# Will this change to a Trainium2 kernel pass its check?

The kernel runs 3 model parts in a row (siglip, confl, internlm) on the 8 cores of one Trainium2 chip. It is written with Tile and Bass and kept as a source tree under src/, which a build step joins into one file. The check builds it, runs it in the instruction-level simulator with the race detector on, and compares the outputs with a reference. The source before the change passes.

## The change

~~~diff
--- a/src/common/plan.py
+++ b/src/common/plan.py
@@ -14,7 +14,7 @@
 def tables():
     yield chain(0, 2176, ("ident", [128, 128], BF), ("sel", [128, 2, 32], BF), ("gsum", [128, 128], F), ("selg", [4, 128], BF), ("perm", [128, 128], BF),
                 ("fold", [128, 32], F), ("ident32", [128, 128], F))
-    yield chain(2176, 11072, ("colS", [128, 18], BF), ("colC", [128, 96], BF), ("vecS", [128, 64], F), ("vecC", [128, 96], F), ("taps", [128, 15], F),
+    yield chain(2176, 11072, ("biasA", [128, 9], BF), ("gainA", [128, 9], F), ("colC", [128, 96], BF), ("vecS", [128, 64], F), ("vecC", [128, 96], F), ("taps", [128, 15], F),
                 ("brow", [4, 8, 288], BF), ("qkvb", [128, 6], F))
     yield chain(11072, 22528, ("xown", [128, 2, 288], F), ("xn0", [128, 288], BF), ("xn1", [128, 288], BF), ("tmp0", [128, 288], F), ("tmp1", [128, 288], F),
                 ("normO", [128, 2, 256], BF), ("hsend0", [128, 288], BF), ("hsend1", [128, 288], BF), ("st", [128, 2, 6], F),
--- a/src/common/sems.py
+++ b/src/common/sems.py
@@ -3,7 +3,7 @@
 con_pool con_dve col_act fin fin1 fin2 res_in vec_in2 vec_in3 n1_dve n1_pe n1_evd n1_act qk_pe qk_dve qk_act v_pe v_act v_dve res_pe res_act
 vec_in cst_dve cst_pool vec_pe vec_dve rot_pe rot_dve rot_act tab_pe tab_dve tab_act
 glu_pe glu_act glu_dve cv_pe cv_dve cv_tr cv_act
-sent kt_pe kt_act il_pe il_dve il_act fold_dve il_fold fold_pe fold_w hand_pe y_dve""".split()
+sent kt_pe kt_act il_pe il_dve il_act fold_dve il_fold fold_pe fold_w fold_k hand_pe y_dve""".split()
 HALVES = ["own_pe", "own_dve"]
 REMOTE = ["gat0", "gat1", "sct00", "sct01", "sct10", "sct11", "conv", "yout0", "yout1", "last", "free"]
 class Sems:
--- a/src/schedule.py
+++ b/src/schedule.py
@@ -22,7 +22,6 @@
     vectors.load(nc.scalar, vs, a["rowS"], s.vec_in)
     splan.load(nc, a, stream, ins)
     consts.make(nc, a, s)
-    entry.residual_load(nc, a, s, ins, nc.scalar.partition_id())
     splan.load_rest(nc, a, stream, ins)
     pid = nc.sync.partition_id()
     cplan.load(nc, a, stream, ins, pid)
@@ -35,7 +34,9 @@
     ps, loaded = a.f32(7, vs.w), (s.vec_in, 16 * len(vs.loads))
     vectors.columns(nc, a, vs, a["rowS"], ps, loaded, s.vec_pe, slice(0, 18))
     nc.scalar.wait_ge(s.vec_pe, 1)
-    nc.scalar.copy(a["colS"][:, :], ps[:, 0:18]).then_inc(s.col_act, 1)
+    nc.scalar.copy(a["biasA"][:, :], ps[:, 0:9])
+    nc.scalar.copy(a["gainA"][:, :], ps[:, 9:18]).then_inc(s.col_act, 1)
+    entry.residual_load(nc, a, s, ins, nc.scalar.partition_id())
     nc.tensor.wait_ge(s.col_act, 1)
     vectors.columns(nc, a, vs, a["rowS"], ps, loaded, s.vec_pe, slice(18, None))
 def later_loads(nc, a, s, stream, ins):
--- a/src/siglip/entry.py
+++ b/src/siglip/entry.py
@@ -44,6 +44,7 @@
         nc.scalar.dma_start(out=a["x64"][16 * t : 16 * t + 16, :], in_=ins["siglip_x"][bass.ds(pid * 16 + 128 * t, 16), :]).then_inc(s.res_in, 16)
 def residual(nc, a, s):
     nc.tensor.wait_ge(s.res_in, 64)
+    nc.tensor.wait_ge(s.qk_act, 2)
     for h in range(2):
         ps, r = a.f32(5 + h, W), slice(32 * h, 32 * h + 32)
         for g in range(4):
--- a/src/siglip/layer.py
+++ b/src/siglip/layer.py
@@ -5,22 +5,25 @@
 ACT = mybir.ActivationFunctionType
 def start(nc, a, s, stream, rows, finish):
     qkv.fold(nc, a, s, stream)
-    entry.residual(nc, a, s)
     for pair in range(2):
         for j in range(2):
             entry.statistics(nc, a, 2 * pair + j, stream.at(plan.X0 + 2 * pair + j))
         entry.normalize(nc, a, s, pair)
         if pair == 0:
-            qkv.scale(nc, a, s)
+            qkv.scale(nc, a, s, 0)
         for j in range(2):
             entry.turn(nc, a, s, 2 * pair + j)
             entry.keep(nc, a, s, 2 * pair + j)
         if pair == 0:
+            qkv.scale_k(nc, a, s)
             finish()
             qkv.biases(nc, a, s, rows)
+        else:
+            qkv.scale(nc, a, s, 2)
         qkv.keys(nc, a, s, pair)
     qkv.keep(nc, a, s)
     qkv.values(nc, a, s)
+    entry.residual(nc, a, s)
 def mixes(nc, a, s, stream):
     q = lambda hd, t: a["qT"][0:DH, hd, t * 128 : t * 128 + 128]
     k = lambda hd: a["kT"][0:DH, hd, :]
@@ -33,6 +36,7 @@
     exchange.credit(nc, s, s.free, *(a[n][:] for n in ("recv0", "recv1", "hall0", "hall1")))
     nc.gpsimd.wait_ge(s.free, exchange.ARRIVE)
     nc.vector.wait_ge(s.res_act, 2)
+    nc.tensor.wait_ge(s.res_act, 2)
     vectors.spread(nc, a, (4, 7), a["brow"][:, 2:4, :], a["normS"], (stream.at(plan.GM), stream.at(plan.BM)), (s.tab_pe, 0), (s.tab_act, 0))
     nc.tensor.wait_ge(s.tab_act, 2)
     nc.vector.wait_ge(s.tab_act, 2)
--- a/src/siglip/qkv.py
+++ b/src/siglip/qkv.py
@@ -5,7 +5,7 @@
 ACT = mybir.ActivationFunctionType
 BANKS = (4, 7, 5, 6)
 def fold(nc, a, s, stream):
-    t, w, ps, bias = nc.tensor, a["sw_qkv"], a.f32(4, 6), a["colS"][:, 0:9]
+    t, w, ps, bias = nc.tensor, a["sw_qkv"], a.f32(4, 6), a["biasA"]
     t.wait_ge(s.col_act, 1)
     for i in range(3):
         t.wait_ge(*stream.at(plan.WQ + i))
@@ -14,12 +14,17 @@
             for c in range(K):
                 x = t.matmul(out, w[:, i, c, hd * DH : hd * DH + DH], bias[:, c : c + 1], start=c == 0, stop=c == K - 1, skip_group_check=True)
         x.then_inc(s.fold_pe, 1)
-def scale(nc, a, s):
-    w, gain = a["sw_qkv"], a["colS"][:, 9:18]
+def scale(nc, a, s, i):
+    w = a["sw_qkv"][:, i, :, :]
     nc.vector.wait_ge(s.col_act, 1)
-    for i in range(3):
-        nc.vector.wait_ge(s.fold_pe, i + 1)
-        nc.vector.tensor_tensor(w[:, i, :, :], w[:, i, :, :], gain.unsqueeze(2).broadcast_to([128, K, QKV]), ALU.mult).then_inc(s.fold_w, 1)
+    nc.vector.wait_ge(s.fold_pe, i + 1)
+    nc.vector.tensor_tensor(w, w, a["gainA"][:, :].unsqueeze(2).broadcast_to([128, K, QKV]), ALU.mult).then_inc(s.fold_w, 1)
+def scale_k(nc, a, s):
+    nc.scalar.wait_ge(s.fold_pe, 2)
+    for c in range(K):
+        w = a["sw_qkv"][:, 1, c, :]
+        x = nc.scalar.activation(w, w, ACT.Copy, scale=a["gainA"][:, c : c + 1])
+    x.then_inc(s.fold_k, 1)
 def biases(nc, a, s, rows):
     nc.vector.wait_ge(s.fold_pe, 3)
     nc.vector.tensor_tensor(a["qkvb"][0:DH, :], a.f32(4, 6)[0:DH, :], rows[0:DH, 0:6], ALU.add).then_inc(s.fold_dve, 1)
@@ -29,10 +34,9 @@
     t.wait_ge(s.n1_evd, 2 * h + 2)
     if not h:
         t.wait_ge(s.fold_dve, 1)
-        t.wait_ge(s.res_act, 2)
     for g in range(4):
         i, hd = g // 2, g % 2
-        t.wait_ge(s.fold_w, i + 1)
+        t.wait_ge(*((s.fold_w, 1), (s.fold_k, 1))[i])
         ps = a.f32(BANKS[g])[0:DH, h * 256 : h * 256 + 256]
         for c in range(K):
             x = t.matmul(ps, w[:, i, c, hd * DH : hd * DH + DH], h1[:, c, h * 256 : h * 256 + 256], start=c == 0, stop=c == K - 1, skip_group_check=True)
@@ -49,7 +53,7 @@
             nc.vector.tensor_scalar(a["qT"][0:DH, hd, :], ps, b, SCALE, ALU.add, ALU.mult).then_inc(s.qk_dve, 1)
 def values(nc, a, s):
     t, h1, w = nc.tensor, a["h1"], a["sw_qkv"]
-    t.wait_ge(s.fold_w, 3)
+    t.wait_ge(s.fold_w, 2)
     for u in range(4):
         ps = a.f32(u, QKV)
         for c in range(K):
~~~

## Review

The diff moves entry.residual behind qkv.values on the tensor queue, adds a tensor wait for qk_act at 2, and moves tensor's wait for res_act at 2 from keys to mixes. The question for this grep is which lines in src/ raise or await res_in, res_act, res_pe, qk_act, qk_dve, qk_pe, col_act and the fold semaphores, and who still reads colS.

~~~text
$ grep -rnE 'res_in|res_act|res_pe|qk_act|qk_dve|qk_pe|col_act|fold_w|fold_pe|fold_dve|colS|\bx64\b' src
src/schedule.py:38:    nc.scalar.copy(a["colS"][:, :], ps[:, 0:18]).then_inc(s.col_act, 1)
src/schedule.py:39:    nc.tensor.wait_ge(s.col_act, 1)
src/common/plan.py:17:    yield chain(2176, 11072, ("colS", [128, 18], BF), ("colC", [128, 96], BF), ("vecS", [128, 64], F), ("vecC", [128, 96], F), ("taps", [128, 15], F),
src/common/plan.py:25:                ("st1", [128, 4, 3, 6], F), ("mv1", [128, 4, 2], F), ("nx1", [128, 2, 2], F), ("nw1", [128, 2, 2, 2], F), ("x64", [64, 1152], BF))
src/common/sems.py:3:con_pool con_dve col_act fin fin1 fin2 res_in vec_in2 vec_in3 n1_dve n1_pe n1_evd n1_act qk_pe qk_dve qk_act v_pe v_act v_dve res_pe res_act
src/common/sems.py:6:sent kt_pe kt_act il_pe il_dve il_act fold_dve il_fold fold_pe fold_w hand_pe y_dve""".split()
src/siglip/layer.py:30:    for sem in (s.qk_dve, s.qk_act, s.v_act, s.v_dve):
src/siglip/layer.py:35:    nc.vector.wait_ge(s.res_act, 2)
src/siglip/qkv.py:8:    t, w, ps, bias = nc.tensor, a["sw_qkv"], a.f32(4, 6), a["colS"][:, 0:9]
src/siglip/qkv.py:9:    t.wait_ge(s.col_act, 1)
src/siglip/qkv.py:16:        x.then_inc(s.fold_pe, 1)
src/siglip/qkv.py:18:    w, gain = a["sw_qkv"], a["colS"][:, 9:18]
src/siglip/qkv.py:19:    nc.vector.wait_ge(s.col_act, 1)
src/siglip/qkv.py:21:        nc.vector.wait_ge(s.fold_pe, i + 1)
src/siglip/qkv.py:22:        nc.vector.tensor_tensor(w[:, i, :, :], w[:, i, :, :], gain.unsqueeze(2).broadcast_to([128, K, QKV]), ALU.mult).then_inc(s.fold_w, 1)
src/siglip/qkv.py:24:    nc.vector.wait_ge(s.fold_pe, 3)
src/siglip/qkv.py:25:    nc.vector.tensor_tensor(a["qkvb"][0:DH, :], a.f32(4, 6)[0:DH, :], rows[0:DH, 0:6], ALU.add).then_inc(s.fold_dve, 1)
src/siglip/qkv.py:31:        t.wait_ge(s.fold_dve, 1)
src/siglip/qkv.py:32:        t.wait_ge(s.res_act, 2)
src/siglip/qkv.py:35:        t.wait_ge(s.fold_w, i + 1)
src/siglip/qkv.py:39:        x.then_inc(s.qk_pe, 1)
src/siglip/qkv.py:45:            nc.scalar.wait_ge(s.qk_pe, 5 + g)
src/siglip/qkv.py:46:            nc.scalar.activation(a["kT"][0:DH, hd, :], ps, ACT.Identity, bias=b).then_inc(s.qk_act, 1)
src/siglip/qkv.py:48:            nc.vector.wait_ge(s.qk_pe, 5 + g)
src/siglip/qkv.py:49:            nc.vector.tensor_scalar(a["qT"][0:DH, hd, :], ps, b, SCALE, ALU.add, ALU.mult).then_inc(s.qk_dve, 1)
src/siglip/qkv.py:52:    t.wait_ge(s.fold_w, 3)
src/siglip/entry.py:44:        nc.scalar.dma_start(out=a["x64"][16 * t : 16 * t + 16, :], in_=ins["siglip_x"][bass.ds(pid * 16 + 128 * t, 16), :]).then_inc(s.res_in, 16)
src/siglip/entry.py:46:    nc.tensor.wait_ge(s.res_in, 64)
src/siglip/entry.py:50:            i = nc.tensor.matmul(ps[32 * g : 32 * g + 32, :], a["ident"][r, r], a["x64"][r, W * g : W * g + W], start=True, stop=True, skip_group_check=True)
src/siglip/entry.py:51:        i.then_inc(s.res_pe, 1)
src/siglip/entry.py:52:        nc.scalar.wait_ge(s.res_pe, h + 1)
src/siglip/entry.py:53:        nc.scalar.copy(a["xown"][:, h, 0:W], ps).then_inc(s.res_act, 1)
~~~

The grep listed the raisers and waiters: colS is read in src/siglip/qkv.py lines 8 and 18, which the diff changes, and qk_act is raised at line 46. From the qkv.py hunks, which banks do keys, keep and values use, and which readers empty them?

~~~text
$ cat -n src/siglip/qkv.py | sed -n '1,75p'
1	from concourse import mybir
2	from src.siglip import plan
3	from src.siglip.config import DH, HEADS, K, QKV, SCALE
4	ALU = mybir.AluOpType
5	ACT = mybir.ActivationFunctionType
6	BANKS = (4, 7, 5, 6)
7	def fold(nc, a, s, stream):
8	    t, w, ps, bias = nc.tensor, a["sw_qkv"], a.f32(4, 6), a["colS"][:, 0:9]
9	    t.wait_ge(s.col_act, 1)
10	    for i in range(3):
11	        t.wait_ge(*stream.at(plan.WQ + i))
12	        for hd in range(HEADS):
13	            out = ps[0:DH, 2 * i + hd : 2 * i + hd + 1]
14	            for c in range(K):
15	                x = t.matmul(out, w[:, i, c, hd * DH : hd * DH + DH], bias[:, c : c + 1], start=c == 0, stop=c == K - 1, skip_group_check=True)
16	        x.then_inc(s.fold_pe, 1)
17	def scale(nc, a, s):
18	    w, gain = a["sw_qkv"], a["colS"][:, 9:18]
19	    nc.vector.wait_ge(s.col_act, 1)
20	    for i in range(3):
21	        nc.vector.wait_ge(s.fold_pe, i + 1)
22	        nc.vector.tensor_tensor(w[:, i, :, :], w[:, i, :, :], gain.unsqueeze(2).broadcast_to([128, K, QKV]), ALU.mult).then_inc(s.fold_w, 1)
23	def biases(nc, a, s, rows):
24	    nc.vector.wait_ge(s.fold_pe, 3)
25	    nc.vector.tensor_tensor(a["qkvb"][0:DH, :], a.f32(4, 6)[0:DH, :], rows[0:DH, 0:6], ALU.add).then_inc(s.fold_dve, 1)
26	def keys(nc, a, s, h):
27	    t, h1, w = nc.tensor, a["h1"], a["sw_qkv"]
28	    t.wait_ge(s.n1_act, 2 * h + 2)
29	    t.wait_ge(s.n1_evd, 2 * h + 2)
30	    if not h:
31	        t.wait_ge(s.fold_dve, 1)
32	        t.wait_ge(s.res_act, 2)
33	    for g in range(4):
34	        i, hd = g // 2, g % 2
35	        t.wait_ge(s.fold_w, i + 1)
36	        ps = a.f32(BANKS[g])[0:DH, h * 256 : h * 256 + 256]
37	        for c in range(K):
38	            x = t.matmul(ps, w[:, i, c, hd * DH : hd * DH + DH], h1[:, c, h * 256 : h * 256 + 256], start=c == 0, stop=c == K - 1, skip_group_check=True)
39	        x.then_inc(s.qk_pe, 1)
40	def keep(nc, a, s):
41	    for g in range(4):
42	        i, hd = g // 2, g % 2
43	        ps, b = a.f32(BANKS[g])[0:DH, :], a["qkvb"][0:DH, g : g + 1]
44	        if i:
45	            nc.scalar.wait_ge(s.qk_pe, 5 + g)
46	            nc.scalar.activation(a["kT"][0:DH, hd, :], ps, ACT.Identity, bias=b).then_inc(s.qk_act, 1)
47	        else:
48	            nc.vector.wait_ge(s.qk_pe, 5 + g)
49	            nc.vector.tensor_scalar(a["qT"][0:DH, hd, :], ps, b, SCALE, ALU.add, ALU.mult).then_inc(s.qk_dve, 1)
50	def values(nc, a, s):
51	    t, h1, w = nc.tensor, a["h1"], a["sw_qkv"]
52	    t.wait_ge(s.fold_w, 3)
53	    for u in range(4):
54	        ps = a.f32(u, QKV)
55	        for c in range(K):
56	            x = t.matmul(ps, h1[:, c, u * 128 : u * 128 + 128], w[:, 2, c, :], start=c == 0, stop=c == K - 1)
57	        x.then_inc(s.v_pe, 1)
58	        eng, sem = ((nc.scalar, s.v_act), (nc.vector, s.v_dve))[u % 2]
59	        eng.wait_ge(s.v_pe, u + 1)
60	        (eng.tensor_copy if u % 2 else eng.copy)(a["V"][:, u, 0:QKV], ps).then_inc(sem, 1)
~~~

The grep placed residual at src/siglip/entry.py lines 45 to 53, with res_in awaited and res_act raised there. From that hunk, which banks does it fill?

~~~text
$ cat -n src/siglip/entry.py | sed -n '1,60p'
1	from concourse import bass, mybir
2	from src.common.rsqrt import rsqrt
3	from src.siglip import plan
4	from src.siglip.config import EPS, K, W
5	ALU = mybir.AluOpType
6	CUT = 5
7	def statistics(nc, a, t, loaded):
8	    v, x, st = nc.vector, a["xnat"][:, t, :], a["st1"][:, t, :, :]
9	    v.wait_ge(*loaded)
10	    for i in range(3):
11	        v.bn_stats(st[:, i, :], x[:, i * 384 : i * 384 + 384])
12	    v.drain()
13	    v.bn_aggr(a["mv1"][:, t, :], st)
14	def normalize(nc, a, s, pair):
15	    v, mv, nx = nc.vector, a["mv1"], a["nx1"][:, pair, :]
16	    v.drain()
17	    v.tensor_scalar(nx, mv[:, 2 * pair : 2 * pair + 2, 1], -1.0, -EPS, ALU.mult, ALU.add)
18	    r = rsqrt(v, nx, a["nw1"][:, pair, :, :])
19	    v.drain()
20	    for j in range(2):
21	        t = 2 * pair + j
22	        if pair:
23	            v.wait_ge(s.n1_pe, 2 * j + 2)
24	        v.tensor_scalar(a[f"xn1_{j}"][:, :], a["xnat"][:, t, :], mv[:, t, 0:1], r[:, j : j + 1], ALU.subtract, ALU.mult).then_inc(s.n1_dve, 1)
25	def turn(nc, a, s, t):
26	    p, xn = nc.tensor, a[f"xn1_{t % 2}"][:, :].rearrange("r (p c) -> r c p", c=K)
27	    p.wait_ge(s.n1_dve, t + 1)
28	    for first, last, b, sem in ((0, CUT, 0, s.n1_act), (CUT, K, 2, s.n1_evd)):
29	        if t > 1:
30	            p.wait_ge(sem, t - 1)
31	        for c in range(first, last):
32	            o = (c - first) * 128
33	            i = p.transpose(a.b16(b + t % 2)[:, o : o + 128], xn[:, c, :], a["ident"][:, :])
34	        i.then_inc(s.n1_pe, 1)
35	def keep(nc, a, s, t):
36	    out = a["h1"][:, :, t * 128 : t * 128 + 128]
37	    view = lambda b, n: a.b16(b + t % 2)[:, 0 : n * 128].rearrange("p (c t) -> p c t", c=n)
38	    nc.scalar.wait_ge(s.n1_pe, 2 * t + 1)
39	    nc.scalar.copy(out[:, 0:CUT, :], view(0, CUT)).then_inc(s.n1_act, 1)
40	    nc.vector.wait_ge(s.n1_pe, 2 * t + 2)
41	    nc.vector.tensor_copy(out[:, CUT:K, :], view(2, K - CUT)).then_inc(s.n1_evd, 1)
42	def residual_load(nc, a, s, ins, pid):
43	    for t in range(4):
44	        nc.scalar.dma_start(out=a["x64"][16 * t : 16 * t + 16, :], in_=ins["siglip_x"][bass.ds(pid * 16 + 128 * t, 16), :]).then_inc(s.res_in, 16)
45	def residual(nc, a, s):
46	    nc.tensor.wait_ge(s.res_in, 64)
47	    for h in range(2):
48	        ps, r = a.f32(5 + h, W), slice(32 * h, 32 * h + 32)
49	        for g in range(4):
50	            i = nc.tensor.matmul(ps[32 * g : 32 * g + 32, :], a["ident"][r, r], a["x64"][r, W * g : W * g + W], start=True, stop=True, skip_group_check=True)
51	        i.then_inc(s.res_pe, 1)
52	        nc.scalar.wait_ge(s.res_pe, h + 1)
53	        nc.scalar.copy(a["xown"][:, h, 0:W], ps).then_inc(s.res_act, 1)
~~~

In src/siglip/qkv.py keys and keep use banks 4, 7, 5 and 6, values uses banks 0 to 3, and src/siglip/entry.py line 48 fills banks 5 and 6. Open: reuse of those banks, a longer life of x64, order of the two copies under col_act, the new scalar work. From the schedule hunk, what precedes fold?

~~~text
$ cat -n src/schedule.py | sed -n '1,80p'
1	from concourse import mybir
2	from src.common import consts, outputs, own, plan, vectors
3	from src.common.arena import Arena
4	from src.common.sems import Sems
5	from src.common.stream import Stream
6	from src.common.warm import warm
7	from src.confl import attn, chain, conv, ff, tables
8	from src.confl import plan as cplan
9	from src.confl import qkv as cqkv
10	from src.internlm import keys, mix, scores, spread
11	from src.internlm import plan as iplan
12	from src.internlm import qkv as iqkv
13	from src.siglip import entry
14	from src.siglip import layer as siglip
15	from src.siglip import plan as splan
16	BF = mybir.dt.bfloat16
17	TAIL = "vC0 vC1 hI it1 it2 rot vN snew qb qI sT im isum iP iPb idiag iPT hall1 ident ident32 ics iw_qkv kTc xown recv0 sel selg brow st mv tot nw tmp0 normO gsum y1_0 y1_1"
18	LAST = "vN idiag iPT vC0 vC1 mixI iw_o part0 recv0 perm y1_1 sel y2"
19	LATER = "vC0 vC1 y2 mixI y1_0 hI it1 it2 rot vN snew qb qI sT im isum iP iPb idiag iPT".split()
20	def prologue(nc, a, s, stream, ins, vs, vc, vt):
21	    splan.vectors(vs, ins)
22	    vectors.load(nc.scalar, vs, a["rowS"], s.vec_in)
23	    splan.load(nc, a, stream, ins)
24	    consts.make(nc, a, s)
25	    entry.residual_load(nc, a, s, ins, nc.scalar.partition_id())
26	    splan.load_rest(nc, a, stream, ins)
27	    pid = nc.sync.partition_id()
28	    cplan.load(nc, a, stream, ins, pid)
29	    cplan.vectors(vc, vt, ins, pid)
30	    iplan.vectors(vc, ins)
31	    vectors.load(nc.sync, vt, a["rowT"], s.vec_in3)
32	    vectors.load_columns(nc.sync, vc, a["colC"], s.vec_in2)
33	    iplan.keys(nc, a, stream, ins, 0)
34	    nc.tensor.wait_ge(s.con_dve, 1)
35	    ps, loaded = a.f32(7, vs.w), (s.vec_in, 16 * len(vs.loads))
36	    vectors.columns(nc, a, vs, a["rowS"], ps, loaded, s.vec_pe, slice(0, 18))
37	    nc.scalar.wait_ge(s.vec_pe, 1)
38	    nc.scalar.copy(a["colS"][:, :], ps[:, 0:18]).then_inc(s.col_act, 1)
39	    nc.tensor.wait_ge(s.col_act, 1)
40	    vectors.columns(nc, a, vs, a["rowS"], ps, loaded, s.vec_pe, slice(18, None))
41	def later_loads(nc, a, s, stream, ins):
42	    nc.sync.wait_ge(s.gat[1], 48)
43	    nc.sync.wait_ge(s.vec_pe, 3)
44	    iplan.keys(nc, a, stream, ins, 1)
45	    iplan.weights(nc, a, stream, ins)
46	    iplan.last(nc, a, stream, ins)
47	def blocks(nc, a, s, stream, vs, vc, vt, full):
48	    S, C = (lambda n: a["vecS"][:, vs.col[n] :]), (lambda n: a["vecC"][:, vc.col[n] :])
49	    C1 = lambda n: C(n)[:, 0:1]
50	    key = lambda c: keys.chunk(nc, a, s, stream, c, (4, 7))
51	    got = lambda h, k, row, factor: chain.collect(nc, a, s, h, k, cplan.ROW[row][1], factor, stream.at(cplan.ROW[row][0]))
52	    take = lambda h: chain.handover(nc, a, s, h, 1, 288, stream.at(splan.BD))
53	    go = lambda h, k, n: chain.settle(nc, a, s, h, k, n)
54	    out = lambda h, k: own.launch(nc, a, s, h, k, 256)
55	    def finish():
56	        vectors.keep(nc, a.f32(7, vs.w), a["vecS"][:, 0 : vs.w], (s.vec_pe, 2), s.vec_dve)
57	        for eng in (nc.scalar, nc.vector, nc.tensor):
58	            eng.wait_ge(s.vec_dve, 1)
59	    siglip.start(nc, a, s, stream, S("b_q"), finish)
60	    siglip.mixes(nc, a, s, stream)
61	    nc.tensor.wait_ge(s.at_x, 4)
62	    key(0)
63	    up_bias = a["vecS"][:, vs.col["b_up"] : vs.col["b_up"] + 4], S("b_up_t")
64	    siglip.up(nc, a, s, stream, 0, up_bias, {})
65	    nc.tensor.wait_ge(s.kt_act, 2)
66	    vectors.columns(nc, a, vt, a["rowT"], a.f32(4, 15), (s.vec_in3, 16), s.vec_pe)
67	    vectors.keep(nc, a.f32(4, 15), a["taps"][:, :], (s.vec_pe, 3), s.vec_dve)
68	    vectors.keep(nc, a["colC"][:, 0 : vc.w], a["vecC"][:, 0 : vc.w], (s.vec_in2, 16 * len(vc.loads)), s.vec_dve)
69	    for eng in (nc.scalar, nc.vector, nc.tensor):
70	        eng.wait_ge(s.vec_dve, 3)
71	    tables.expand(nc, a, s, stream, a["taps"])
72	    siglip.down(nc, a, s, stream, 0, {})
73	    tables.turn(nc, a, s, stream)
74	    nc.vector.wait_ge(s.tab_act, 7)
75	    siglip.up(nc, a, s, stream, 1, up_bias, {3: lambda: take(0)})
76	    siglip.down(nc, a, s, stream, 1, {0: lambda: go(0, 1, 0), "last": lambda: out(0, 1)})
77	    up1 = lambda h, hooks: ff.up(nc, a, s, stream, h, "f1", 10 + 4 * h, 2, C("b_f1up"), cplan.F1UP, hooks)
78	    down1 = lambda h, hooks: ff.down(nc, a, s, stream, h, "f1", 10 + 4 * h, (24 + 4 * h, 18 + 4 * h, 6), cplan.F1DOWN, hooks)
79	    up1(0, {2: lambda: take(1)})
80	    down1(0, {0: lambda: go(1, 1, 0), "last": lambda: out(1, 1)})
~~~

src/siglip/entry.py lines 45 to 53 show that residual awaits res_in at 64, reads x64 and writes xown. From the layer hunk, which instructions follow residual?

~~~text
$ cat -n src/siglip/layer.py | sed -n '1,75p'
1	from concourse import mybir
2	from src.common import attention, exchange, mlp, own, vectors
3	from src.siglip import entry, plan, qkv
4	from src.siglip.config import D, DH, EPS, FF, K, W
5	ACT = mybir.ActivationFunctionType
6	def start(nc, a, s, stream, rows, finish):
7	    qkv.fold(nc, a, s, stream)
8	    entry.residual(nc, a, s)
9	    for pair in range(2):
10	        for j in range(2):
11	            entry.statistics(nc, a, 2 * pair + j, stream.at(plan.X0 + 2 * pair + j))
12	        entry.normalize(nc, a, s, pair)
13	        if pair == 0:
14	            qkv.scale(nc, a, s)
15	        for j in range(2):
16	            entry.turn(nc, a, s, 2 * pair + j)
17	            entry.keep(nc, a, s, 2 * pair + j)
18	        if pair == 0:
19	            finish()
20	            qkv.biases(nc, a, s, rows)
21	        qkv.keys(nc, a, s, pair)
22	    qkv.keep(nc, a, s)
23	    qkv.values(nc, a, s)
24	def mixes(nc, a, s, stream):
25	    q = lambda hd, t: a["qT"][0:DH, hd, t * 128 : t * 128 + 128]
26	    k = lambda hd: a["kT"][0:DH, hd, :]
27	    v = lambda c, hd: a["V"][:, c, hd * DH : hd * DH + DH]
28	    mix = lambda hd, h: a["mixT"][0:DH, hd, h * 256 : h * 256 + 256]
29	    bias = lambda hd: a["qkvb"][0:DH, 4 + hd : 5 + hd]
30	    for sem in (s.qk_dve, s.qk_act, s.v_act, s.v_dve):
31	        nc.tensor.wait_ge(sem, 2)
32	    nc.gpsimd.wait_ge(s.v_pe, 4)
33	    exchange.credit(nc, s, s.free, *(a[n][:] for n in ("recv0", "recv1", "hall0", "hall1")))
34	    nc.gpsimd.wait_ge(s.free, exchange.ARRIVE)
35	    nc.vector.wait_ge(s.res_act, 2)
36	    vectors.spread(nc, a, (4, 7), a["brow"][:, 2:4, :], a["normS"], (stream.at(plan.GM), stream.at(plan.BM)), (s.tab_pe, 0), (s.tab_act, 0))
37	    nc.tensor.wait_ge(s.tab_act, 2)
38	    nc.vector.wait_ge(s.tab_act, 2)
39	    hooks = {5: lambda: project(nc, a, s, stream, 0, {}), 8: lambda: collect(nc, a, s, stream, 0)}
40	    attention.run(nc, a, s, 0, q, k, v, mix, bias, DH, 0, hooks)
41	    project(nc, a, s, stream, 1, {0: lambda: settle(nc, a, s, 0), "last": lambda: own.launch(nc, a, s, 0, 0, W)})
42	    collect(nc, a, s, stream, 1)
43	    settle(nc, a, s, 1)
44	    own.launch(nc, a, s, 1, 0, W)
45	def project(nc, a, s, stream, h, hooks):
46	    lhs = lambda m, u: a["mixT"][0:DH, m, h * 256 + u * 128 : h * 256 + u * 128 + 128]
47	    ready = [(s.at_x, 2 * h + 1), (s.at_x, 2 * h + 2)]
48	    mlp.down(nc, a, s, h, (6 * h, 3 * h, 3 * h), D, lhs, [DH, DH], a["sw_o"], ready, stream.at(plan.WO), True, hooks)
49	def settle(nc, a, s, h):
50	    own.average(nc, a, s, h, 0)
51	    own.normalize(nc, a, s, h, 0, W, EPS, a["normS"][:, 0, :], a["normS"][:, 1, :])
52	def up(nc, a, s, stream, h, bias, hooks):
53	    cols = a["sw_up"][:, :, 0:512].rearrange("p c (q m) -> p c m q", m=4)
54	    w = lambda c, m: cols[:, c, m, :] if m < 4 else a["sw_up"][:, c, 512:538]
55	    mlp.up(nc, a, s, h, 5 * h, K, w, FF, ACT.Gelu_apprx_tanh, lambda m: bias[0][:, m : m + 1] if m < 4 else bias[1][:, 0:1], 1, stream.at(plan.UP), hooks)
56	def down(nc, a, s, stream, h, hooks):
57	    lhs = lambda m, u: a[f"hid{h}"][0 : FF[m], m, u * 128 : u * 128 + 128]
58	    ready = [(s.up_act, 5 * h + m + 1) for m in range(5)]
59	    nc.tensor.wait_ge(*stream.at(plan.DOWN_T))
60	    mlp.down(nc, a, s, h, (12 + 6 * h, 6 + 6 * h, 6), D, lhs, FF, a["sw_down"], ready, stream.at(plan.DOWN), False, hooks)
61	def collect(nc, a, s, stream, h):
62	    own.total(nc, a, s, h, 0, W, a["brow"][:, 0, 0:W], stream.at(plan.BO))
63	    own.update(nc, a, s, h, 0, W)
~~~

The plan hunk replaces colS by biasA and gainA in one chain, and the first grep put x64 at src/common/plan.py line 25. From these two, which tiles share the bytes of x64?

~~~text
$ cat -n src/common/plan.py | sed -n '1,75p'
1	from concourse import mybir
2	BF, F = mybir.dt.bfloat16, mybir.dt.float32
3	SLAB = 208896
4	def chain(o, end, *items):
5	    out = {}
6	    for name, shape, dtype in items:
7	        n = 4 if dtype == F else 2
8	        for s in shape[1:]:
9	            n *= s
10	        out[name] = (o, shape, dtype)
11	        o += -(-n // 32) * 32
12	    assert o <= end, (items[0][0], o, end)
13	    return out
14	def tables():
15	    yield chain(0, 2176, ("ident", [128, 128], BF), ("sel", [128, 2, 32], BF), ("gsum", [128, 128], F), ("selg", [4, 128], BF), ("perm", [128, 128], BF),
16	                ("fold", [128, 32], F), ("ident32", [128, 128], F))
17	    yield chain(2176, 11072, ("colS", [128, 18], BF), ("colC", [128, 96], BF), ("vecS", [128, 64], F), ("vecC", [128, 96], F), ("taps", [128, 15], F),
18	                ("brow", [4, 8, 288], BF), ("qkvb", [128, 6], F))
19	    yield chain(11072, 22528, ("xown", [128, 2, 288], F), ("xn0", [128, 288], BF), ("xn1", [128, 288], BF), ("tmp0", [128, 288], F), ("tmp1", [128, 288], F),
20	                ("normO", [128, 2, 256], BF), ("hsend0", [128, 288], BF), ("hsend1", [128, 288], BF), ("st", [128, 2, 6], F),
21	                ("mv", [128, 2, 2], F), ("tot", [128, 2, 4], F), ("nw", [128, 2, 2, 4], F), ("y0_0", [128, 288], BF), ("y0_1", [128, 288], BF), ("y1_0", [128, 256], BF), ("y1_1", [128, 256], BF), ("y2", [128, 256], BF))
22	    yield chain(22528, 55296, ("hall0", [128, 8, 288], BF), ("hall1", [128, 8, 288], BF), ("part0", [128, 2, 1152], BF), ("part1", [128, 2, 1152], BF),
23	                ("recv0", [128, 2, 1152], BF), ("recv1", [128, 2, 1152], BF), ("hid0", [128, 5, 256], BF), ("hid1", [128, 5, 256], BF))
24	    yield chain(22528, 50176, ("h1", [128, 9, 512], BF), ("xnat", [128, 4, 1152], BF), ("xn1_0", [128, 1152], BF), ("xn1_1", [128, 1152], BF),
25	                ("st1", [128, 4, 3, 6], F), ("mv1", [128, 4, 2], F), ("nx1", [128, 2, 2], F), ("nw1", [128, 2, 2, 2], F), ("x64", [64, 1152], BF))
26	    yield chain(55296, 67776, ("qT", [128, 2, 512], BF), ("kT", [128, 2, 512], BF), ("V", [128, 4, 144], BF), ("P", [128, 3, 512], BF),
27	                ("PT", [128, 2, 512], BF), ("mixT", [128, 2, 512], BF), ("sm", [128, 4, 4], F))
28	    yield chain(67776, 86272, ("cs", [128, 2, 4, 32], BF), ("cexp", [128, 8, 128], BF), ("cosT", [128, 512], BF), ("sinT", [128, 512], BF), ("swap", [128, 128], BF),
29	                ("diag", [128, 15, 128], BF), ("uT", [128, 526], BF), ("qraw", [128, 512], BF), ("kraw", [128, 512], BF), ("vraw", [128, 2, 256], BF), ("rt", [128, 2, 256], F),
30	                ("sig", [128, 2, 256], F), ("cst", [128, 4, 6], F), ("cmv", [128, 4, 2], F), ("csq", [128, 2, 4], F), ("ctot", [128, 2, 4], F), ("cstall", [128, 8, 8], F), ("cn", [128, 4, 128], BF))
31	    yield chain(67776, 86272, ("hI", [128, 8, 128], BF), ("it1", [128, 384], F), ("it2", [128, 384], F), ("rot", [128, 384], F), ("vN", [128, 128], BF),
32	                ("snew", [128, 2], F), ("qb", [128, 256], BF), ("qI", [128, 128, 2], BF), ("sT", [128, 256], F), ("im", [128, 4], F), ("isum", [128, 8], F),
33	                ("iP", [128, 2, 128], F), ("iPb", [128, 2, 128], BF), ("idiag", [128, 2, 128], BF), ("iPT", [128, 128, 2], BF), ("mixI", [128, 256], BF))
34	    yield chain(77536, 86272, ("rowL", [4, 10, 256], BF))
35	    yield chain(94880, 128480, ("sw_qkv", [128, 3, 9, 144], BF), ("sw_o", [72, 2, 1152], BF), ("sw_up", [128, 9, 538], BF), ("sw_down", [128, 5, 1152], BF))
36	    yield chain(86272, 102656, ("vC0", [128, 64, 128], BF))
37	    yield chain(102656, 110848, ("iw_o", [128, 2, 2048], BF))
38	    yield chain(112096, 128480, ("vC1", [128, 64, 128], BF))
39	    yield chain(128480, 175584, ("cw_f1up", [128, 8, 512], BF), ("cw_f1down", [128, 4, 1024], BF), ("cw_qkv", [128, 3, 8, 128], BF), ("cw_o", [128, 1, 1024], BF),
40	                ("cw_pw1", [128, 2, 8, 128], BF), ("cw_pw2", [128, 1, 1024], BF), ("cw_f2up", [128, 8, 512], BF), ("cw_f2down", [128, 4, 1024], BF))
41	    yield chain(128480, 144864, ("iw_qkv", [128, 16, 512], BF))
42	    yield chain(175584, SLAB, ("kTc", [128, 128, 128], BF), ("ics", [128, 2, 64], BF))
43	    yield chain(55296, 67776, ("rowS", [1, 5632], BF))
44	    yield chain(191968, 208352, ("rowT", [1, 1920], BF))
45	    yield chain(86272, 94880, ("normS", [128, 2, 288], BF), ("normL", [128, 8, 256], BF))
~~~

By the sizes in src/common/plan.py lines 22 to 25, x64 lies at 45952 to 48256, inside recv1 (45568 to 50176); src/siglip/layer.py lines 32 and 33 credit recv1 after v_pe 4, and residual now follows values. From the name exchange.credit: what does it do with recv1?

~~~text
$ cat -n src/common/exchange.py | sed -n '1,80p'
1	ARRIVE = 16
2	def gather(nc, s, out, src, sem):
3	    return nc.gpsimd.remote_dma_broadcast_einops(out, src, remote_sem=sem, local_sem=s.sent, repeat="R p f -> S p R f")
4	def scatter(nc, s, out, src, sem):
5	    return nc.gpsimd.remote_dma_broadcast_einops(out, src, remote_sem=sem, local_sem=s.sent, rearrange="R (S i) u f -> S (R i) u f")
6	def credit(nc, s, sem, *bufs):
7	    i = nc.gpsimd.remote_sem_update_broadcast(sem, s.sent, release=list(bufs))
8	    assert i.ins.remote_sem_inc() == ARRIVE, i.ins.remote_sem_inc()
~~~

The plan lines also put rowS at 55296 under qT, kT and V. src/siglip/layer.py line 48 sends its products through mlp.down, with res_act awaited on vector alone in line 35. From the name mlp.down: which recv tile does the send of each half fill, and which waits stand ahead of that send?

~~~text
$ cat -n src/common/mlp.py | sed -n '1,70p'
1	from concourse import mybir
2	from src.common import exchange, tokens
3	from src.common.exchange import ARRIVE
4	ACT = mybir.ActivationFunctionType
5	def up(nc, a, s, h, n, K, w, sizes, func, bias, arrived, loaded, hooks):
6	    t, hall, hid = nc.tensor, a[f"hall{h}"], a[f"hid{h}"]
7	    t.wait_ge(s.gat[h], ARRIVE * arrived)
8	    t.wait_ge(*loaded)
9	    for m, rows in enumerate(sizes):
10	        ps = a.f32((n + m) % 2, 256)
11	        if n + m > 1:
12	            t.wait_ge(s.up_act, n + m - 1)
13	        for c in range(K):
14	            i = t.matmul(ps[0:rows, :], w(c, m), tokens.half(hall, c), start=c == 0, stop=c == K - 1)
15	        i.then_inc(s.up_pe, 1)
16	        nc.scalar.wait_ge(s.up_pe, n + m + 1)
17	        nc.scalar.activation(hid[0:rows, m, :], ps[0:rows, :], func, bias=bias(m)[0:rows, 0:1]).then_inc(s.up_act, 1)
18	        hooks.get(m, lambda: None)()
19	def pieces(D):
20	    return [(u, lo, min(512, D - lo)) for u in range(2) for lo in range(0, D, 512)]
21	def down(nc, a, s, h, n, D, lhs, sizes, w, ready, loaded, both, hooks):
22	    t, part, count = nc.tensor, a[f"part{h}"], len(pieces(D)) // 2
23	    t.wait_ge(*loaded)
24	    t.wait_ge(s.dn_act, n[1])
25	    t.wait_ge(s.dn_dve, n[2])
26	    for q, (u, lo, cols) in enumerate(pieces(D)):
27	        ps, dve = a.f32(2 + q % 2, cols), both and q % 2
28	        if q > 1:
29	            t.wait_ge(*((s.dn_dve, n[2] + q // 2) if dve else (s.dn_act, n[1] + (q // 2 if both else q - 1))))
30	        for m, rows in enumerate(sizes):
31	            if q == 0 or (u == 1 and lo == 0):
32	                t.wait_ge(*ready[m] if q == 0 else ready[-1])
33	            i = t.matmul(ps, lhs(m, u), w[0:rows, m, lo : lo + cols], start=m == 0, stop=m == len(sizes) - 1)
34	        i.then_inc(s.dn_pe, 1)
35	        eng = nc.vector if dve else nc.scalar
36	        eng.wait_ge(s.dn_pe, n[0] + q + 1)
37	        out = part[:, u, lo : lo + cols]
38	        (eng.tensor_copy(out, ps) if dve else eng.copy(out, ps)).then_inc(s.dn_dve if dve else s.dn_act, 1)
39	        hooks.get(q, lambda: None)()
40	        if q % count == count - 1:
41	            u and hooks.get("last", lambda: None)()
42	            nc.gpsimd.wait_ge(s.dn_act, n[1] + (q // 2 if both else q) + 1)
43	            nc.gpsimd.wait_ge(s.dn_dve, n[2] + ((q + 1) // 2 if both else 0))
44	            exchange.scatter(nc, s, a[f"recv{h}"][:, u : u + 1, 0:D], part[:, u : u + 1, 0:D], s.sct[h][u])
~~~

src/common/exchange.py line 7 hands recv1 to remote_sem_update_broadcast as release; src/common/mlp.py lines 42 to 44 scatter after dn_act and dn_dve. The residual matmuls that read x64 now stand behind v_pe 4. From the name release: where do the libraries say what the detector makes of released tiles?

~~~text
$ grep -rnE 'remote_sem_update_broadcast|release=|released|def drain\(|in.order complet|complete in order|completes? in program order' lib/concourse
(library or docs, not printed)
~~~

From src/siglip/layer.py lines 61 to 63, collect calls own.total and own.update, and mlp.down waits dn_dve before its scatter. On which engine does own.total wait for the scatters, and which engine reads xown?

~~~text
$ cat -n src/common/own.py | sed -n '1,60p'
1	from concourse import mybir
2	from src.common import exchange
3	from src.common.exchange import ARRIVE
4	from src.common.rsqrt import rsqrt
5	ALU = mybir.AluOpType
6	BANK = 5
7	def total(nc, a, s, h, k, W, bias, *loaded):
8	    t, ps, recv, sel = nc.tensor, a.f32(BANK + h, W), a[f"recv{h}"], a["sel"]
9	    t.wait_ge(s.own_dve[h], 2 * k)
10	    for load in loaded:
11	        t.wait_ge(*load)
12	    t.matmul(ps[:, :], a["selg"][:, :], bias, start=True, stop=False, skip_group_check=True)
13	    for u in range(2):
14	        t.wait_ge(s.sct[h][u], ARRIVE * (k + 1))
15	        for g in range(4):
16	            i = t.matmul(ps[32 * g : 32 * g + 32, :], sel[:, u, :], recv[:, u, g * W : g * W + W], start=False, stop=u == 1, skip_group_check=True)
17	    i.then_inc(s.own_pe[h], 1)
18	def update(nc, a, s, h, k, W, factor=1.0):
19	    v, x = nc.vector, a["xown"][:, h, 0:W]
20	    v.wait_ge(s.own_pe[h], 2 * k + 1)
21	    v.scalar_tensor_tensor(x, a.f32(BANK + h, W), factor, x, ALU.mult, ALU.add)
22	    v.drain()
23	    rows(nc, a, s, h, W)
24	def rows(nc, a, s, h, W):
25	    v, st, mv = nc.vector, a["st"][:, h, :], a["mv"][:, h, :]
26	    v.bn_stats(st, a["xown"][:, h, 0:W])
27	    v.drain()
28	    v.bn_aggr(mv, st)
29	    v.drain()
30	    v.scalar_tensor_tensor(mv[:, 1:2], mv[:, 0:1], mv[:, 0:1], mv[:, 1:2], ALU.mult, ALU.add).then_inc(s.own_dve[h], 1)
31	def average(nc, a, s, h, k):
32	    nc.tensor.wait_ge(s.own_dve[h], 2 * k + 1)
33	    nc.tensor.matmul(a.f32(BANK + h, 2), a["gsum"][:, :], a["mv"][:, h, :], start=True, stop=True).then_inc(s.own_pe[h], 1)
34	def moments(nc, a, s, h, k, eps):
35	    v, ps, tot = nc.vector, a.f32(BANK + h, 2), a["tot"][:, h, :]
36	    v.wait_ge(s.own_pe[h], 2 * k + 2)
37	    v.tensor_scalar(tot[:, 1:2], ps[:, 1:2], eps, None, ALU.add)
38	    v.drain()
39	    v.scalar_tensor_tensor(tot[:, 2:3], ps[:, 0:1], ps[:, 0:1], tot[:, 1:2], ALU.mult, ALU.subtract)
40	    return ps[:, 0:1], rsqrt(v, tot[:, 2:3], a["nw"][:, h, :, 0:1])
41	def normalize(nc, a, s, h, k, W, eps, gain, bias):
42	    v, xn, tmp, K = nc.vector, a[f"xn{h}"][:, 0:W], a[f"tmp{h}"][:, 0:W], W // 32
43	    mean, r = moments(nc, a, s, h, k, eps)
44	    v.scalar_tensor_tensor(tmp, a["xown"][:, h, 0:W], mean, gain, ALU.subtract, ALU.mult)
45	    v.drain()
46	    v.scalar_tensor_tensor(xn, tmp, r, bias, ALU.mult, ALU.add)
47	    v.drain()
48	    v.transpose(a[f"hsend{h}"][:, 0:W].rearrange("p (c t) -> p c t", c=K), xn.rearrange("p (q c) -> p c q", c=K)).then_inc(s.own_dve[h], 1)
49	def launch(nc, a, s, h, k, W):
50	    nc.gpsimd.wait_ge(s.own_dve[h], 2 * k + 2)
51	    exchange.gather(nc, s, a[f"hall{h}"][:, :, 0:W], a[f"hsend{h}"][:, 0:W], s.gat[h])
~~~

src/common/own.py line 14 awaits sct on the tensor engine, so half 1's scatter stands behind it, while xown is read on vector behind res_act. The library grep left release unexplained. From exchange.py line 7: which documentation lines tell what release does at the credit itself?

~~~text
$ grep -rnE '\brelease\b.*(buf|tile|access|write|read|sem|AP|race|peer|remote|credit)|[Cc]redit.*(race|release|buffer)|remote_sem_update' docs
(library or docs, not printed)
~~~

The docs grep did not settle what the detector checks at the signal. From release in exchange.py: what do the library's lines say that it checks for accesses behind the credit?

~~~text
$ grep -rnE '``release``|`release`|release: |\brelease\b.*(buffer|race|peer|tensor|remote write|AP\b|overwrit)|(race|access|write).*\brelease=?\b' lib/concourse
(library or docs, not printed)
~~~

The library lines did not show whether the detector counts a release as an access. The release check, the activation's tile scale and completion order on scalar remain open. Does the changed kernel run clean?

## Verdict

1. The change splits colS into biasA and gainA, moves K's scaling to scalar under fold_k, and puts residual behind values. 2. Banks 5 and 6: res_act 2 stood ahead of keys. Now residual waits qk_act 2, raised only by the two scalar activations in qkv.py lines 44 to 46 that empty these banks; own.total uses banks 5 and 6 behind tensor's new res_act wait. 3. Counts: fold_w 1 is Q, fold_w 2 is V and fold_k is K; each scaling follows its fold_pe count, and fold_pe follows col_act, so gainA is ordered. 4. Blocking: scalar issues keep, then the values copies, then residual's copies; tensor issues keys, values, residual. No cycle appears. 5. The heaviest risk: x64 (45952 to 48256) lies in recv1, whose credit in layer.py lines 32 and 33 waits v_pe 4, formerly behind residual and now ahead of it. A sender's recv1 scatter likely still follows: own.py line 14 holds its tensor engine for half 0's scatters, which come after each core's residual in tensor order. Whether 16 counts every core, and where attention runs hook 8, was not read. 6. Open: whether release counts as an access at the credit, whether scalar activations complete in order, and whether Copy takes a tile scale. They weigh less than the closed lines, so a pass is likely.

Forecast: passes.

## The check

~~~text
tile_stack_siglip_confl_internlm.py: 37 modules, 1317 lines
Relative error of output 0 in the simulator: 3.627e-03
Relative error of output 1 in the simulator: 4.877e-03
Relative error of output 2 in the simulator: 6.304e-03
1 passed
~~~

## What the pass rests on

The check passed with relative errors of 3.627e-03, 4.877e-03 and 6.304e-03, so it shows no fault, though not which guard mattered. The added wait in src/siglip/entry.py is for qk_act, from keep in src/siglip/qkv.py. Does the detector report the scalar read of banks 5 and 6 against the residual matmuls without it?

The wait for qk_act at 2 keeps the residual matmuls out of banks 5 and 6 until the two scalar activations of src/siglip/qkv.py have read the key sums there into kT. Tensor reaches residual after values, and the waits read in keys and values (n1_act, n1_evd, fold_dve, fold_w, fold_k) do not follow those activations. Without the wait nothing read orders the scalar reads against the tensor writes, so the race detector should report a data race on bank 5 or 6, even if the bytes happen to come out right.

~~~diff
--- a/src/siglip/entry.py
+++ b/src/siglip/entry.py
@@ -44,7 +44,6 @@
         nc.scalar.dma_start(out=a["x64"][16 * t : 16 * t + 16, :], in_=ins["siglip_x"][bass.ds(pid * 16 + 128 * t, 16), :]).then_inc(s.res_in, 16)
 def residual(nc, a, s):
     nc.tensor.wait_ge(s.res_in, 64)
-    nc.tensor.wait_ge(s.qk_act, 2)
     for h in range(2):
         ps, r = a.f32(5 + h, W), slice(32 * h, 32 * h + 32)
         for g in range(4):
~~~

The build should succeed and the run should end with RaceCondition, between a residual matmul on the tensor engine and a scalar activation that reads PSUM bank 5 or 6.

~~~text
tile_stack_siglip_confl_internlm.py: 37 modules, 1316 lines
E   concourse.bass_interp.WorkerRaceCondition: Worker process crashed during simulation: 1 (exit code 1), 2 (exit code 1), 3 (exit code 1), 4 (exit code 1), 5 (exit code 1), 6 (exit code 1), 7 (exit code 1), 8 (exit code 1)
E   Worker 1 raised bass_rust.PsumBankConflict: PSUM bank conflict (core 0): PE WRITE(bank5) and the earlier Activation READ(bank5) both use PSUM bank 5, partitions 0-31, and nothing orders them: the earlier instruction is Activation instruction #27 and engine PE is only synchronized with Activation instructions through #26. Two engines may not access one 2048-byte PSUM bank within the same 32-partition quadrant at the same time, reads included and whether or not their bytes overlap (here partitions 0-71 on Activation and 0-31 on PE): the bank is one single-ported RAM per partition and the hardware does not arbitrate. On trn2 the NEFF runs to completion and NRT reports TRAINIUM_NC_ERROR_TYPE_PSUM_COLLISION (NRT_EXEC_COMPLETED_WITH_ERR, code 1004), a colliding read can return corrupted data and a colliding Activation or DVE write is mostly dropped; measured for every pairing of a PE write, an Activation read or write and a DVE read or write in one block, clean across quadrants and across banks. Order the two with a semaphore wait, or put them on different banks. (neuron-cc's scheduler
E   Prior Instruction I-693 : ACT Activation wait:S[qk_pe]>=7 out=[dt.bfloat16@timed_kernel/kT_144_set:[[1024, 72], [1, 512]]] in=[dt.float32@bank5_set:[[512, 72], [1, 512]], dt.float32@timed_kernel/qkvb_108_set+2:[[6, 72], [1, 1]], 1, 0] func=ActivationFunctionType.Identity  update:S[qk_act]++1 layer=timed_kernel
E   Current Instruction I-742 :  PE Matmult wait:S[res_in]>=64 out=[dt.float32@bank5_set:[[512, 32], [1, 288]]] in=[dt.bfloat16@timed_kernel/x64_142_set:[[1152, 32], [1, 288]], dt.bfloat16@timed_kernel/ident_94_set:[[128, 32], [1, 32]]] start_tensor_calc=True stop_tensor_calc=True tile_size=(32, 32) tile_position=(0, 0)  layer=timed_kernel
E   Prior READ AP: PhysicalAccessPattern(ap=[[512, 72], [1, 512]], offset=0, dtype=dt.float32, dynamic_ap_info=None, memref='bank5', memsetref='bank5_set', shape_register=None, bass_ap=None)
E   Current WRITE AP: PhysicalAccessPattern(ap=[[512, 32], [1, 288]], offset=0, dtype=dt.float32, dynamic_ap_info=None, memref='bank5', memsetref='bank5_set', shape_register=None, bass_ap=None)
E   Prior Instruction Traceback:
E     File "test_sim_stack_siglip_confl_internlm.py", line 1161, in test_tile_stack_siglip_confl_internlm
E       _rtest()
E     File "test_sim_stack_siglip_confl_internlm.py", line 867, in test_tile_stack_siglip_confl_internlm
E       _ret = tile_stack_siglip_confl_internlm_kernel(tc, ins, outs)
E     File "src/main.py:6, in tile_stack_siglip_confl_internlm_kernel
E       schedule__run(tc, ins, outs)
E     File "src/schedule.py:153, in schedule__run
E       schedule__blocks(nc, a, s, stream, vs, vc, vt, full)
E     File "src/schedule.py:60, in schedule__blocks
E       siglip_layer__start(nc, a, s, stream, S("b_q"), finish)
E     File "src/siglip/layer.py:24, in siglip_layer__start
E       siglip_qkv__keep(nc, a, s)
E     File "src/siglip/qkv.py:50, in siglip_qkv__keep
E       nc.scalar.activation(a["kT"][0:siglip_config__DH, hd, :], ps, siglip_qkv__ACT.Identity, bias=b).then_inc(s.qk_act, 1)
E   Current Instruction Traceback:
E     File "test_sim_stack_siglip_confl_internlm.py", line 1161, in test_tile_stack_siglip_confl_internlm
E       _rtest()
E     File "test_sim_stack_siglip_confl_internlm.py", line 867, in test_tile_stack_siglip_confl_internlm
E       _ret = tile_stack_siglip_confl_internlm_kernel(tc, ins, outs)
E     File "src/main.py:6, in tile_stack_siglip_confl_internlm_kernel
E       schedule__run(tc, ins, outs)
E     File "src/schedule.py:153, in schedule__run
E       schedule__blocks(nc, a, s, stream, vs, vc, vt, full)
E     File "src/schedule.py:60, in schedule__blocks
E       siglip_layer__start(nc, a, s, stream, S("b_q"), finish)
E     File "src/siglip/layer.py:26, in siglip_layer__start
E       siglip_entry__residual(nc, a, s)
E     File "src/siglip/entry.py:50, in siglip_entry__residual
E       i = nc.tensor.matmul(ps[32 * g : 32 * g + 32, :], a["ident"][r, r], a["x64"][r, siglip_config__W * g : siglip_config__W * g + siglip_config__W], start=True, stop=True, skip_group_check=True)
E   (The other workers' errors are in this exception's `raised`, and on stderr.)
1 failed
~~~

## Why

In the changed kernel, residual in src/siglip/entry.py writes PSUM banks 5 and 6, from which keep's scalar activations in src/siglip/qkv.py first read the key sums into kT. Tensor's wait for qk_act at 2 orders these writes behind those reads, and that kernel passed. With this one line removed, worker 1 raised PsumBankConflict on bank 5: a residual matmul against the kT activation, with nothing ordering them. The runs do not isolate bank 6, the credit of recv1, in whose bytes x64 lies, or the orders by fold_k and col_act.

In the source before the change and in the version that passed, a tensor wait on scalar's count (res_act, then qk_act) separated the uses of banks 5 and 6 by residual and by keys; the version without it failed.

Read before the verdict: src/siglip/qkv.py:1-75, src/siglip/entry.py:1-60, src/schedule.py:1-80, src/siglip/layer.py:1-75, src/common/plan.py:1-75, src/common/exchange.py:1-80, src/common/mlp.py:1-70, src/common/own.py:1-60.
